# Will this change to a Trainium2 kernel pass its check?

The kernel runs 3 model parts in a row (tinyllama, hgrn, minicpm2) on the 8 cores of one Trainium2 chip. It is written with Tile and Bass and kept as a source tree under src/, which a build step joins into one file. The check builds it, runs it in the instruction-level simulator with the race detector on, and compares the outputs with a reference. The source before the change passes.

## The change

~~~diff
--- a/src/hgrn/plan.py
+++ b/src/hgrn/plan.py
@@ -7,10 +7,10 @@
     ("row3", 768, "gatesA", "gatesB", 2), ("gate_pre", 768, "gatesA", "gatesB", 2), ("gate_tanh", 768, "gatesA", "gatesB", 2),
     ("keep", 768, "gatesA", "gatesB", 4), ("leave", 768, "gatesA", "gatesB", 2), ("feed", 768, "gatesA", "gatesB", 4),
     ("lift2", 768, "gatesA", "gatesB", 2), ("side2", 384, "gatesA", "gatesB", 4), ("trail", 768, "gatesA", "gatesB", 4),
-    ("z", 384, "gatesA", "mix", 4), ("z_full", 3072, "upB", "proj2B"), ("z_half", 3456, "upB", "proj2B"),
-    ("xn2", 1536, "downB", "proj3", 2), ("xg2", 768, "downB", "mix", 2), ("xg2_allA", 6144, "upB", "proj3"), ("xg2_allB", 6144, "gatesB", "proj3"),
-    ("row4", 768, "mid", "proj3", 2), ("hid2", 1536, "mid", "proj3", 3),
-    ("part2", 6144, "up2", "up3", 2), ("recv2A", 6144, "gatesB", "proj3"), ("recv2T", 768, "gatesB", "proj3"), ("recv2D", 5376, "tail", "proj3"),
+    ("z", 384, "gatesA", "mix", 4), ("z_full", 3072, "upB", "tail"), ("z_half", 3456, "upB", "tail"), ("z_fullT", 384, "gatesB", "tail"), ("z_halfT", 448, "gatesB", "tail"),
+    ("xn2", 1536, "downB", "proj3", 3), ("xg2", 768, "downB", "mix", 3), ("xg2_allA", 6144, "upB", "proj3"), ("xg2_allT", 768, "gatesB", "proj3"), ("xg2_allD", 5376, "gatesB", "proj3"),
+    ("row4", 768, "mid", "proj3", 3), ("hid2", 1536, "mid", "proj3", 3),
+    ("part2", 6144, "up2", "up3", 2), ("recv2A", 6144, "gatesB", "proj3"), ("recv2T", 768, "gatesB", "proj3"), ("recv2D", 5376, "tail", "up3"),
     ("y1", 1536, "up2", "fin3"), ("x3", 100, "tail", "up3"), ("x3_all", 832, "gatesB", "qkv3"),
 ]
 def rows_192(name):
@@ -31,15 +31,14 @@
 def join_ends(cx):
     for t in cx.stream.arrived["wg2"]:
         cx.nc.scalar.copy(t[:, :, 192:256], t[:, :, 384:448])
-def _half(c):
-    every = [128, 8, 2 * c.n]
+def _part(c):
     return {
         "z": [("z_full", c.name, [128, 8, c.n], BF16), ("z_half", c.name, [128, 9, c.n], BF16)],
-        "xg2": [("xg2_all", c.name, every, BF16)],
+        "xg2": [("xg2_all", c.name, [128, 8, 2 * c.n], BF16)],
         "xg2 sums ": [("sums_all", "xg2" + c.name, [8, c.n], F32)],
-        "y1": [("dram", "y1" + c.name, [8, c.n // c.groups, c.groups * 256], BF16)],
+        "part2": [("recv2", c.name, [128, 8, 2 * c.n], BF16)],
     }
-EXCHANGES = {name + c.name: tiles for c in (A, B) for name, tiles in _half(c).items()}
-EXCHANGES |= {"part2" + c.name: [("recv2", c.name, [128, 8, 2 * c.n], BF16)] for c in (A, TAIL, BODY)}
+EXCHANGES = {name + c.name: tiles for c in (A, TAIL, BODY) for name, tiles in _part(c).items()}
+EXCHANGES |= {"y1" + c.name: [("dram", "y1" + c.name, [8, c.n // c.groups, c.groups * 256], BF16)] for c in (A, B)}
 EXCHANGES["x3"] = [("x3_all", "", [128, 8, 50], BF16)]
 
--- a/src/hgrn/project.py
+++ b/src/hgrn/project.py
@@ -1,10 +1,12 @@
 from src.common import matmul, residual
+from src.common.chunks import within
 from src.common.ctx import F32
 from src.tinyllama.project import send
-def run(cx, chunk, bank):
-    nc, y, n = cx.nc, cx["y0" + chunk.name], chunk.n
+def run(cx, chunk, whole, bank):
+    nc, n = cx.nc, chunk.n
+    y = cx["y0" + whole.name][:, :, within(chunk, whole)]
     ps = cx.bank([128, 2, n], F32, (bank,))
-    nc.tensor.matmul(ps[:], lhsT=cx["ident"][:], rhs=y[:], start=True, stop=False)
+    nc.tensor.matmul(ps[:], lhsT=cx["ident"][:], rhs=y, start=True, stop=False)
     for m in range(2):
         nc.tensor.matmul(ps[:, m], lhsT=cx["bias_o"][:, m * 128 : m * 128 + 128], rhs=cx["ones_row"][:, :n], start=False, stop=False)
     targets = [(ps[:, m], lambda k, m=m: cx.stream.ktile("wp2", k)[:, m * 128 : m * 128 + 128]) for m in range(2)]
--- a/src/hgrn/scan.py
+++ b/src/hgrn/scan.py
@@ -1,5 +1,6 @@
+from src.common.chunks import within
 from src.common.ctx import ALU, BF16, F32
-def run(cx, chunk):
+def run(cx, chunk, parts):
     nc, n, sent = cx.nc, chunk.n, []
     before = cx.live.get("trails", [None, None])
     trails = []
@@ -12,6 +13,8 @@
         sent.append(z)
         trails.append(trail)
     cx.live["trails"] = trails
-    cx.exchange.send_192("z" + chunk.name, cx["z_full" + chunk.name], cx["z_half" + chunk.name], sent[0][:], sent[1][:])
-    yield
+    for part in parts:
+        tokens, name = within(part, chunk), part.name
+        cx.exchange.send_192("z" + name, cx["z_full" + name], cx["z_half" + name], *(z[:, tokens] for z in sent))
+        yield
 
--- a/src/schedule.py
+++ b/src/schedule.py
@@ -15,8 +15,8 @@
     ("mixA", "mixB", "xg1A", "xg1B", "xg1 sums A", "xg1 sums B"),
     ("part1A", "y0gA", "y0g sums A"),
     ("zA", "part1B", "xg2A", "xg2 sums A", "y0gB", "y0g sums B"),
-    ("zB", "y0A", "xg2B", "xg2 sums B", "part2A", "y0B", "part2T", "x3"),
-    ("part2D", "m", "x4", "y1A", "y1B", "y2"),
+    ("zT", "xg2T", "xg2 sums T", "zD", "y0A", "part2T", "x3", "xg2D", "xg2 sums D", "part2A", "y0B"),
+    ("m", "x4", "part2D", "y1A", "y1B", "y2"),
 )
 ORDERED = {getattr(mybir.EngineType, e) for e in ("PE", "Activation", "DVE", "Pool", "SP")}
 ANY = tuple(range(7))
@@ -82,8 +82,8 @@
     go(up)
     cx.stream.feed("wgu2_rest")
     p2.join_ends(cx)
-    go(gates.run(cx, A, (0, 1, 2, 3, 4)), scan.run(cx, A))
-    down, projected = mlp1.down(cx, B, ANY), project2.run(cx, A, 6)
+    go(gates.run(cx, A, (0, 1, 2, 3, 4)), scan.run(cx, A, [A]))
+    down, projected = mlp1.down(cx, B, ANY), project2.run(cx, A, A, 6)
     go(down)
     turning = cache.turn(cx, lambda: cx.spare)
     cx.spare = (2, 3)
@@ -98,37 +98,38 @@
     gated = gates.run(cx, B, (0, 1, 2, 3, 4))
     cx.stream.hold(some(gated, 1))
     cx.stream.feed("wd2", "wq3")
-    go(gated, scan.run(cx, B))
+    go(gated)
+    sent = scan.run(cx, B, [TAIL, BODY])
+    some(sent, 1)
     qkv3.prepare(cx)
-    down, projected = mlp2.down(cx, A, ANY), project2.run(cx, B, 6)
-    some(up, 1)
     go(up)
-    some(down, 1)
+    projected, down = project2.run(cx, TAIL, B, 6), mlp2.down(cx, A, ANY)
+    some(projected, 1)
+    some(down, 2)
+    go(projected, sent)
+    some(down, 4)
     go(finish1.store(cx, A, 5))
-    some(down, 5)
-    some(projected, 1)
-    cx.spare = (2, 3)
-    some(turning, 4)
-    go(projected, down, finish1.store(cx, B, 5), turning)
-    tail = mlp2.few(cx, TAIL, B, mlp2.row(cx, B), (0, 1))
+    tail = mlp2.few(cx, TAIL, TAIL, mlp2.row(cx, TAIL), (0, 1))
     cx.stream.hold(some(tail, 1))
     cx.stream.feed("v_past", "wp3")
-    go(tail)
+    go(tail, turning, finish2.reduce(cx, TAIL, TAIL, 6))
+    projected = project2.run(cx, BODY, B, 5)
+    some(projected, 1)
+    go(projected, down, finish1.store(cx, B, 4))
 def minicpm2(cx):
-    body = (unit for stage in (mlp2.up(cx, BODY, B, (4, 5, 6)), mlp2.down(cx, BODY, (4, 5, 6))) for unit in stage)
-    go(finish2.reduce(cx, A, A, 6))
-    some(body, 1)
-    go(finish2.reduce(cx, TAIL, B, 6))
-    some(body, 1)
+    body = (unit for stage in (mlp2.up(cx, BODY, BODY, (4, 5, 6)), mlp2.down(cx, BODY, (4, 5, 6))) for unit in stage)
     asking = qkv3.run(cx)
     cx.stream.hold(some(asking, 1))
     cx.stream.feed("wgu3", "wd3")
+    go(mlp2.row(cx, BODY))
     some(body, 2)
     go(asking)
     scored = scores.run(cx)
     some(scored, 1)
-    go(body, scored, mix.run(cx))
-    go(project3.run(cx), finish2.store(cx, A, 4), finish2.reduce(cx, BODY, B, 5), finish2.store(cx, B, 0))
+    some(body, 2)
+    go(scored, mix.run(cx))
+    some(body, 6)
+    go(finish2.reduce(cx, A, A, 1), project3.run(cx), body, finish2.store(cx, A, 4))
     matmul.keep_warm(cx, 4096, 3)
-    go(mlp3.up(cx), mlp3.down(cx), finish3.run(cx))
+    go(mlp3.up(cx), finish2.reduce(cx, BODY, BODY, 1), finish2.store(cx, B, 2), mlp3.down(cx), finish3.run(cx))
 
~~~

## Review

The change splits the chunk-B exchanges of z and xg2 into TAIL and BODY and moves tile lifetimes in src/hgrn/plan.py. How does src/schedule.py order stages and group exchanges?

~~~text
$ cat -n src/schedule.py | sed -n '1,80p'
1	from concourse import bass, mybir
2	from src.common import arena, consts, matmul, vectors
3	from src.common.chunks import A, B, BODY, TAIL
4	from src.common.ctx import BF16, F32, Ctx
5	from src.common.exchange import Exchange
6	from src.common.stream import Stream
7	from src.common.weave import run as go, some
8	from src.tinyllama import plan as p1, inputs, qkv as qkv1, attention, project as project1, mlp as mlp1, finish as finish1
9	from src.hgrn import plan as p2, gates, scan, project as project2, mlp as mlp2, finish as finish2
10	from src.minicpm2 import plan as p3, cache, qkv as qkv3, scores, mix, project as project3, mlp as mlp3, finish as finish3
11	LOADS = p1.LOADS + p2.LOADS + p3.LOADS
12	BUFFERS = consts.BUFFERS + p1.BUFFERS + p2.BUFFERS + p3.BUFFERS + [b for load in LOADS for b in load.buffers()]
13	EXCHANGES = p1.EXCHANGES | p2.EXCHANGES | p3.EXCHANGES
14	GROUPS = (
15	    ("mixA", "mixB", "xg1A", "xg1B", "xg1 sums A", "xg1 sums B"),
16	    ("part1A", "y0gA", "y0g sums A"),
17	    ("zA", "part1B", "xg2A", "xg2 sums A", "y0gB", "y0g sums B"),
18	    ("zB", "y0A", "xg2B", "xg2 sums B", "part2A", "y0B", "part2T", "x3"),
19	    ("part2D", "m", "x4", "y1A", "y1B", "y2"),
20	)
21	ORDERED = {getattr(mybir.EngineType, e) for e in ("PE", "Activation", "DVE", "Pool", "SP")}
22	ANY = tuple(range(7))
23	def run(tc, ins, outs):
24	    places = arena.solve(BUFFERS)
25	    with tc.tile_pool(name="arena", bufs=1) as sbuf, tc.psum_pool(name="banks", bufs=1) as psum:
26	        cx = Ctx(tc, dict(ins), outs, sbuf, psum, places)
27	        owned = bass.ds((cx.pid % 6) * 256, 256)
28	        for name in ("hgrn_w_o", "minicpm2_w_o"):
29	            cx.ins[name + "_own"] = cx.ins[name][:, owned]
30	        cx.stream = Stream(cx, LOADS)
31	        with tc.manual_schedule(engines=ORDERED):
32	            start(cx)
33	            hgrn(cx, tinyllama(cx))
34	            minicpm2(cx)
35	            cx.exchange.finish()
36	def start(cx):
37	    consts.warm(cx)
38	    consts.identity(cx, "ident", BF16)
39	    consts.identity(cx, "ident32", F32)
40	    inputs.load_angles(cx)
41	    inputs.load(cx)
42	    cx.stream.feed("wo1")
43	    cx.stream.feed("wgu1", count=10)
44	    inputs.load_own(cx)
45	    vectors.load(cx)
46	    cx.stream.feed("wgu1")
47	    cx.exchange = Exchange(cx, [[(name, EXCHANGES[name]) for name in group] for group in GROUPS])
48	def tinyllama(cx):
49	    qkv1.run(cx)
50	    consts.build(cx)
51	    attention.run(cx, {1: lambda: attention.send(cx, A), 2: lambda: attention.send(cx, B)})
52	    vectors.turn(cx)
53	    gates.prepare(cx)
54	    p1.join_ends(cx)
55	    first, second = project1.run(cx, A, 0), project1.run(cx, B, 1)
56	    some(first, 1)
57	    some(second, 1)
58	    go(first, second)
59	    up, scale = mlp1.up_by_rows(cx, A), mlp1.row(cx, A)
60	    cx.stream.hold(some(up, 1))
61	    cx.stream.feed("wd1", "wg2", "wp2", "wgu2", "k_past")
62	    some(up, 6)
63	    some(scale, 1)
64	    some(up, 3)
65	    go(scale)
66	    some(up, 4)
67	    scale, down = mlp1.row(cx, B), mlp1.down(cx, A, ANY)
68	    some(scale, 1)
69	    go(up)
70	    up = mlp1.up(cx, B, early=True)
71	    some(up, 1)
72	    go(scale)
73	    some(up, 2)
74	    go(down)
75	    return up
76	def hgrn(cx, up):
77	    summed = finish1.reduce(cx, A, 6)
78	    some(up, 2)
79	    some(summed, 1)
80	    some(up, 1)
~~~

Those lines showed the exchange groups at 14 to 20. How does src/common/exchange.py assign semaphores, counts and waits to a group?

~~~text
$ cat -n src/common/exchange.py | sed -n '1,74p'
1	from concourse import mybir
2	from concourse.replica_groups import get_cc_xor_peer_info
3	from src.common.ctx import F32
4	GROUPS = [list(range(8))]
5	ARMS = 256
6	FROM_ALL = "recv3"
7	DRAM = "dram"
8	SLOTS = 64
9	ROWS = "R p f -> S p R f"
10	class Exchange:
11	    def __init__(self, cx, groups):
12	        self.cx, self.groups, self.at, self.todo, self.unread = cx, groups, -1, [], {}
13	        self._open_next()
14	    def _open_next(self):
15	        self.at += 1
16	        if self.at == len(self.groups):
17	            return
18	        cx, group = self.cx, self.groups[self.at]
19	        self.todo = [name for name, _ in group]
20	        self._settle()
21	        landing = [self._landing(*tile) for _, tiles in group for tile in tiles]
22	        slots = SLOTS if self.at == 0 else 2 * len(landing)
23	        self.opening = cx.tc.collective(replica_groups=GROUPS, shared_outs=landing, sems=slots, stream=f"group{self.at % 2}")
24	        self.cc = self.opening.__enter__()
25	        self.free = list(self.cc.sems)
26	    def _landing(self, buffer, chunk, shape, dtype):
27	        cx = self.cx
28	        if buffer != DRAM:
29	            tile = cx.tile(buffer, shape, dtype, chunk)
30	            if buffer == FROM_ALL:
31	                cx.nc.gpsimd.memset(tile[:], 0.0)
32	            return tile[:]
33	        cx.live[DRAM + chunk] = cx.nc.dram_tensor(f"landing_{chunk}", list(shape), dtype)
34	        return cx[DRAM + chunk][:, :, :]
35	    def _sent(self, name):
36	        assert self.todo.pop(0) == name, name
37	        if not self.todo:
38	            self.opening.__exit__(None, None, None)
39	            self._open_next()
40	    def _settle(self, loose=2):
41	        for key in list(self.unread)[: max(len(self.unread) - loose, 0)]:
42	            cc, slot, count, sources = self.unread.pop(key)
43	            cc.wait_inc(slot, count, acquire_for_writing=sources, block_collective=True)
44	    def finish(self):
45	        self._settle(0)
46	    def send(self, name, parts, form="repeat"):
47	        assert self.todo[0] == name, (self.todo, name)
48	        self._settle(3)
49	        cc, arrived, read = self.cc, self.free.pop(), self.free.pop()
50	        total = 0
51	        for dst, src, pattern in parts:
52	            total += cc.remote_dma_broadcast_einops(dst, src, remote_sem=arrived, local_sem=read, **{form: pattern})
53	        cc.wait_inc(arrived, total, acquire=[dst for dst, _, _ in parts])
54	        count = len(parts) * self.cx.nc.gpsimd.remote_dma_broadcast_local_sem_inc
55	        self.unread[name] = (cc, read, count, [src for _, src, _ in parts])
56	        self._sent(name)
57	    def send_192(self, name, full, half, sent_full, sent_half):
58	        self.send(name, [(full, sent_full, ROWS), (half[0:64, 1:9], sent_half, ROWS), (half[64:128, 0:8], sent_half, ROWS)])
59	    def send_words(self, name, dst, src):
60	        self.send(name, [(dst[:].bitcast(F32), src[:].bitcast(F32), ROWS)])
61	    def send_to_rank0(self, name, dst, slot, src):
62	        assert self.todo[0] == name, (self.todo, name)
63	        cx, cc, arrived = self.cx, self.cc, self.free.pop()
64	        for arm in cx.tc.SwitchCoreId([mybir.EngineType.Pool], n=ARMS):
65	            rank = arm.logical % 8
66	            peer = _route(arm, rank, 0)
67	            for to, what in zip(slot(rank), src):
68	                cc.remote_dma(to, what, remote_sem=arrived, pid=peer.peer_pid, routing_id=peer.peer_routing_id, dma_engine_mask=peer.peer_dma_mask)
69	            if rank == 0:
70	                engines = len(src) * sum(bin(_route(arm, r, 0).peer_dma_mask).count("1") for r in range(8))
71	                cc.wait_inc(arrived, engines, acquire=[dst])
72	        self._sent(name)
73	def _route(arm, sender, receiver):
74	    return get_cc_xor_peer_info(arm.logical - arm.logical % 8 + sender, sender ^ receiver, node_id_4=arm.node_id_4)
~~~

The schedule lines showed BUFFERS handed to arena.solve at line 24. How does src/common/arena.py turn the stage names of a lifetime into offsets, and what does it treat as overlapping?

~~~text
$ cat -n src/common/arena.py | sed -n '1,33p'
1	import random
2	from src.common.timeline import STAGE
3	LIMIT = 207 * 1024
4	ALIGN = 32
5	TRIES = 4000
6	def solve(buffers):
7	    rows = []
8	    for name, size, first, last, *slots in buffers:
9	        step, slots = -(-size // ALIGN) * ALIGN, slots[0] if slots else 1
10	        rows.append((step * slots, name, STAGE[first], STAGE[last], step, slots))
11	    assert len({r[1] for r in rows}) == len(rows), "two buffers share a name"
12	    tops = []
13	    for seed in range(TRIES):
14	        shuffle = random.Random(seed)
15	        weight = {r[1]: r[0] * (r[3] - r[2] + 2) * shuffle.uniform(0.4, 1.0) for r in rows}
16	        places, top = _place(sorted(rows, key=lambda r: (-weight[r[1]], r[1])))
17	        if top <= LIMIT:
18	            return places
19	        tops.append(top)
20	    raise AssertionError(f"no room: {min(tops)}; needed by stage {_needed(rows)}")
21	def _place(rows):
22	    placed, places = [], {}
23	    for total, name, first, last, step, slots in rows:
24	        at = 0
25	        for low, high in sorted((o, o + t) for o, t, f, l in placed if f <= last and first <= l):
26	            if at + total <= low:
27	                break
28	            at = max(at, high)
29	        placed.append((at, total, first, last))
30	        places[name] = (at, step, slots)
31	    return places, max(o + t for o, t, _, _ in placed)
32	def _needed(rows):
33	    return {stage: sum(r[0] for r in rows if r[2] <= n <= r[3]) for stage, n in STAGE.items()}
~~~

The stage names in src/hgrn/plan.py entries such as upB, tail and proj3 need an order. Which order does src/common/timeline.py set?

~~~text
$ cat -n src/common/timeline.py | sed -n '1,16p'
1	NAMES = (
2	    "in", "qkv", "attn", "proj",
3	    "upA",
4	    "upB",
5	    "gatesA",
6	    "downB",
7	    "mid",
8	    "gatesB",
9	    "up2",
10	    "proj2B",
11	    "tail",
12	    "qkv3", "scores", "mix", "proj3",
13	    "up3", "fin3",
14	)
15	STAGE = {name: n for n, name in enumerate(NAMES)}
16	FIRST, LAST = NAMES[0], NAMES[-1]
~~~

Tiles are reached as cx[name] in the changed lines of src/hgrn/project.py. How does src/common/ctx.py make a tile from a name, and how does it rotate copies and PSUM banks?

~~~text
$ cat -n src/common/ctx.py | sed -n '1,28p'
1	from concourse import mybir
2	BF16, F32, I32 = mybir.dt.bfloat16, mybir.dt.float32, mybir.dt.int32
3	ALU, ACT = mybir.AluOpType, mybir.ActivationFunctionType
4	BANK = 2048
5	class Ctx:
6	    def __init__(self, tc, ins, outs, sbuf, psum, places):
7	        self.tc, self.nc, self.ins, self.outs = tc, tc.nc, ins, outs
8	        self.sbuf, self.psum, self.places = sbuf, psum, places
9	        self.live, self.turns = {}, {}
10	        self.pid = self.nc.sync.partition_id()
11	    def tile(self, name, shape, dtype, chunk=""):
12	        place = name + chunk if name + chunk in self.places else name
13	        offset, step, slots = self.places[place]
14	        turn = self.turns.get(place, 0)
15	        self.turns[place] = turn + 1
16	        size = 2 if dtype == BF16 else 4
17	        for n in shape[1:]:
18	            size *= n
19	        assert size <= step, f"{name}: {size} bytes in a buffer of {step}"
20	        t = self.sbuf.tile(list(shape), dtype, offset=offset + (turn % slots) * step, name=f"{name}{turn}")
21	        self.live[name + chunk] = t
22	        return t
23	    def __getitem__(self, name):
24	        return self.live[name]
25	    def bank(self, shape, dtype, ring):
26	        turn = self.turns.get(ring, 0)
27	        self.turns[ring] = turn + 1
28	        return self.psum.tile(list(shape), dtype, offset=ring[turn % len(ring)] * BANK, name=f"bank{ring[turn % len(ring)]}")
~~~

ctx.py lines 11 to 22 place a tile in the buffer named with the chunk suffix if there is one, else in the buffer of the plain name, and take that buffer's slots in turn; timeline.py orders up2, proj2B, tail, qkv3. The hazards are slot reuse and the pop order of GROUPS. How does src/hgrn/mlp.py use row, few, up and down?

~~~text
$ cat -n src/hgrn/mlp.py | sed -n '1,61p'
1	from src.common import glu, matmul, norm
2	from src.common.chunks import within
3	from src.common.ctx import ACT, ALU, BF16, F32
4	from src.hgrn.config import D, KT, OWNERS
5	def row(cx, whole):
6	    return norm.gathered_row(cx, cx["sums_allxg2" + whole.name][:OWNERS], whole.groups, D, "row4", (7,), whole.name)
7	def up(cx, part, whole, ring, early=False):
8	    x = cx["xg2_all" + whole.name]
9	    tokens = within(part, whole)
10	    hid = cx.tile("hid2", [128, 4, part.n], BF16, part.name)
11	    ktiles = [(k, x[:, k // 2, (k % 2) * whole.n + tokens.start : (k % 2) * whole.n + tokens.stop]) for k in range(KT)]
12	    for i in range(4):
13	        ps = cx.bank([128, 2, part.n], F32, ring)
14	        for side, at in enumerate((i * 128, 512 + i * 128)):
15	            last = matmul.accumulate(cx, [(ps[:, side], lambda k, at=at: cx.stream.ktile("wgu2", k, "wgu2_rest")[:, at : at + 128])], ktiles)
16	        if early and i == 0:
17	            yield last
18	        glu.gated_pair(cx, ps[:], cx["row4" + whole.name][:, tokens], hid[:, i, :])
19	        yield
20	def down(cx, part, ring):
21	    nc, hid, n = cx.nc, cx["hid2" + part.name], part.n
22	    out = cx.tile("part2", [128, 8, 2, n], BF16)
23	    nc.gpsimd.memset(out[:, OWNERS:], 0.0)
24	    for s in range(OWNERS):
25	        ps = cx.bank([128, 2, n], F32, ring)
26	        for m in range(2):
27	            at = s * 256 + m * 128
28	            matmul.accumulate(cx, [(ps[:, m], lambda k, at=at: cx.stream.ktile("wd2", k)[:, at : at + 128])], [(k, hid[:, k, :]) for k in range(4)])
29	        (nc.scalar.copy if s % 2 else nc.vector.tensor_copy)(out[:, s], ps[:])
30	        yield
31	    _send(cx, part, out)
32	def _send(cx, part, out):
33	    recv = cx["recv2" + part.name]
34	    cx.exchange.send("part2" + part.name, [(recv[:], out[:].rearrange("p s m t -> p s (m t)"), "R p S f -> S p R f")], form="rearrange")
35	def few(cx, part, whole, scale, banks):
36	    nc, x, n, tokens = cx.nc, cx["xg2_all" + whole.name], part.n, within(part, whole)
37	    hid = cx.tile("hid2", [128, 4, n], BF16, part.name)
38	    ktiles = [(k, x[:, k // 2, (k % 2) * whole.n + tokens.start : (k % 2) * whole.n + tokens.stop]) for k in range(KT)]
39	    ps = cx.bank([128, 2, 4, n], F32, (banks[0],))
40	    for side in range(2):
41	        for i in range(4):
42	            at = side * 512 + i * 128
43	            last = matmul.accumulate(cx, [(ps[:, side, i], lambda k: cx.stream.ktile("wgu2", k, "wgu2_rest")[:, at : at + 128])], ktiles)
44	    yield last
45	    for _ in scale:
46	        pass
47	    row = cx["row4" + whole.name][:, tokens].unsqueeze(1).to_broadcast([128, 8, n])
48	    pre, side = cx.tile("pre", [128, 2, 4, n], F32), cx.tile("side", [128, 4, n], BF16)
49	    nc.vector.tensor_tensor(out=pre[:].rearrange("p s i t -> p (s i) t"), in0=ps[:].rearrange("p s i t -> p (s i) t"), in1=row, op=ALU.mult)
50	    nc.scalar.activation(out=side[:], in_=pre[:, 0], func=ACT.Silu)
51	    nc.vector.tensor_tensor(out=hid[:], in0=side[:], in1=pre[:, 1], op=ALU.mult)
52	    out = cx.tile("part2", [128, 8, 2, n], BF16)
53	    nc.gpsimd.memset(out[:, OWNERS:], 0.0)
54	    ps = cx.bank([128, OWNERS, 2, n], F32, (banks[1],))
55	    for s in range(OWNERS):
56	        for m in range(2):
57	            at = s * 256 + m * 128
58	            matmul.accumulate(cx, [(ps[:, s, m], lambda k: cx.stream.ktile("wd2", k)[:, at : at + 128])], [(k, hid[:, k, :]) for k in range(4)])
59	    nc.vector.tensor_copy(out[:, :OWNERS], ps[:])
60	    _send(cx, part, out)
61	    yield
~~~

finish2.reduce is called by the change with TAIL, TAIL and with BODY, BODY in place of a chunk B owner. What does src/hgrn/finish.py read from that second argument, and which exchanges does it send?

~~~text
$ cat -n src/hgrn/finish.py | sed -n '1,22p'
1	from src.common import norm, residual
2	from src.common.chunks import TAIL, within
3	from src.common.ctx import ACT, BF16, F32
4	from src.hgrn.config import OWNERS
5	def reduce(cx, part, whole, bank):
6	    y = cx.live.get("y1") or cx.tile("y1", [128, 2, 384], BF16)
7	    old = cx["xn2" + whole.name][:, :, within(part, whole)]
8	    residual.reduce_received(cx, cx["recv2" + part.name], old, y[:, :, part.lo : part.lo + part.n], (bank,))
9	    if part is TAIL:
10	        _send_tail(cx, y[:, :, part.lo : part.lo + part.n])
11	    yield
12	def _send_tail(cx, y):
13	    nc = cx.nc
14	    x3, sq = cx.tile("x3", [128, 50], BF16), cx.tile("sq", [128, 2, 24], BF16)
15	    nc.gpsimd.memset(x3[:, 48:50], 0.0)
16	    nc.vector.tensor_copy(x3[:, 0:48].rearrange("p (m t) -> p m t", m=2), y)
17	    nc.scalar.activation(out=sq[:], in_=y, func=ACT.Square)
18	    norm.square_sums(cx, sq[:], 1, x3[0:24, 48:50].bitcast(F32), (7,))
19	    cx.exchange.send_words("x3", cx["x3_all"], x3)
20	def store(cx, chunk, bank):
21	    residual.store(cx, "y1", cx["y1"][:, :, chunk.lo : chunk.lo + chunk.n], chunk, cx.outs[1], OWNERS, (bank,))
22	    yield
~~~

A hazard is the unsettled send of part2A when part2 turn 2 reuses its slot. The part2A question turns on what wait_inc with acquire_for_writing does to a source tile and what happens when its slot is taken first. Which lines of lib/concourse name acquire_for_writing?

~~~text
$ grep -rnE acquire_for_writing lib/concourse
(library or docs, not printed)
~~~

The grep pointed to tile.py lines 629 to 801, among other files. Which docs lines explain pool tiles placed by offset and an old tile's later use?

~~~text
$ grep -rnE '`offset=|offset=N|\.tile\(.*offset|(older|previous|earlier|old) tile|tile.{0,40}(shar|overlap).{0,30}bytes' docs
(library or docs, not printed)
~~~

The grep pointed to docs/trainium-docs/programming-models/02-tile.md lines 48 to 69 for tile offsets; line 48 has a tile's first write wait for the last use of tiles written earlier on its bytes. What do lines 44 to 72 say of a tile read after a later tile has taken its bytes?

~~~text
$ cat -n docs/trainium-docs/programming-models/02-tile.md | sed -n '44,72p'
(library or docs, not printed)
~~~

02-tile.md line 48 showed that a first write waits for the last use of tiles written earlier on those bytes, and line 62 that the compile stops at one instruction that reads a tile and writes another tile on the same bytes. That makes part2A's late wait decisive. Does tile.py count acquire_for_writing as a use of the source tile?

~~~text
$ cat -n lib/concourse/tile.py | sed -n '744,812p'
(library or docs, not printed)
~~~

Which lines of src/minicpm2 send an exchange or settle one?

~~~text
$ grep -rnE 'send|settle|"h4"|tile\("(side3|hid3|part3)|yield|^def |keep_warm' src/minicpm2
src/minicpm2/mix.py:5:def run(cx):
src/minicpm2/mix.py:17:    yield
src/minicpm2/mix.py:26:    yield
src/minicpm2/mix.py:27:    _send(cx, out)
src/minicpm2/mix.py:28:def _send(cx, out):
src/minicpm2/mix.py:39:    cx.exchange.send_192("m", cx["m_full"], cx["m_half"], mA[:], mB[:])
src/minicpm2/mlp.py:5:def up(cx):
src/minicpm2/mlp.py:7:    h, scale = gained(cx, cx["x4_all"], "minicpm2_g_m", "h4")
src/minicpm2/mlp.py:12:        yield
src/minicpm2/mlp.py:13:    side, hid = cx.tile("side3", [SEQS, HIDDEN], BF16), cx.tile("hid3", [SEQS, HIDDEN], BF16)
src/minicpm2/mlp.py:20:    yield
src/minicpm2/mlp.py:21:def down(cx):
src/minicpm2/mlp.py:28:    nc.scalar.mul(cx.tile("part3", [128, 384], BF16)[:], ps[:], DEPTH)
src/minicpm2/mlp.py:29:    yield
src/minicpm2/project.py:6:def run(cx):
src/minicpm2/project.py:12:    yield
src/minicpm2/project.py:21:    cx.exchange.send_words("x4", cx["x4_all"], x4)
src/minicpm2/project.py:22:    yield
src/minicpm2/plan.py:14:    ("h4", KT * 24 * 2, "up3", "up3"), ("side3", 960, "up3", "up3"), ("hid3", 960, "up3", "up3"), ("hidT3", 192, "up3", "up3"),
src/minicpm2/plan.py:18:def _past(name):
src/minicpm2/plan.py:24:def past(cx, name, b, k):
src/minicpm2/plan.py:26:def _down(ins, t):
src/minicpm2/finish.py:3:def run(cx):
src/minicpm2/finish.py:7:    cx.exchange.send_to_rank0("y2", recv[:], lambda r: [recv[rows, r] for rows in groups], [cx["part3"][rows] for rows in groups])
src/minicpm2/finish.py:22:    yield
src/minicpm2/cache.py:5:def turn(cx, ring):
src/minicpm2/cache.py:14:        yield
src/minicpm2/scores.py:4:def run(cx):
src/minicpm2/scores.py:12:    yield
src/minicpm2/qkv.py:4:def prepare(cx):
src/minicpm2/qkv.py:16:def gained(cx, gathered, gain, name):
src/minicpm2/qkv.py:24:def run(cx):
src/minicpm2/qkv.py:34:    yield last
src/minicpm2/qkv.py:36:def _rotate(cx, flat):
src/minicpm2/qkv.py:47:def _place(cx, turned):
~~~

tile.py lines 797 to 806 showed that wait_inc, on a slot that is not a kept semaphore, passes acquire_for_writing to Pool's remote_wait_inc, and the grep put the m and x4 sends at mix.py 39 and project.py 21. No line was read on how that call records its buffers or on go's interleaving. Does the check stop on the reused part2 slot?

## Verdict

1. The change splits z and xg2 of chunk B into TAIL and BODY, and moves part2A behind part2T and x3 in the group order.
2. part2 has two slots (hgrn/plan.py 13). down for A takes turn 0, few turn 1, BODY's down turn 2, which is A's slot again (ctx.py 14 to 20).
3. Before, part2A preceded part2T and x3, so _settle(2) at the next opening (exchange.py 20, 40 to 43) issued its wait_inc before BODY's down.
4. Now xg2 sums D and part2A are the last two in unread at that opening and stay there. The m send settles none. BODY's six down units then write turn 2, with the memset of mlp.py 23 first. The x4 send settles none, part2D settles xg2 sums D alone, and part2A waits until finish().
5. 02-tile.md 48 makes a first write wait for the last use of older tiles on its bytes. The late wait_inc on Pool names part2A's source (tile.py 797 to 806), so the Pool memset likely waits for a later Pool instruction: a cycle.
6. Open, placement unread: xn2 ends at proj3 but BODY's reduce (hgrn/finish.py 7) follows mlp3.up, where h4 starts (minicpm2/plan.py 14), likely also a cycle.

Forecast: deadlock.

## The check

~~~text
tile_stack_tinyllama_hgrn_minicpm2.py: 41 modules, 1421 lines
E   concourse.bass_interp.DeadlockException: Deadlock detected!
E   Tile part22_4143 (needed by I-4154, InstTensorCopy from src/hgrn/mlp.py:29) is waiting for a slot of tag 'offset=27712 bytes=5376 bufs=1 align_bytes=32' of pool 'arena' (bufs=1); live tiles on the bytes of that tag's free slots: part20_2536.
E   Tile bank5_4175 (needed by I-4176, InstMatmult from src/common/matmul.py:7) is waiting for a slot of tag 'offset=10240 bytes=2048 bufs=1 align_bytes=32' of pool 'banks' (bufs=1); all of that tag's slots are held by bank5_4145.
E   If the tiles on a line above must be live at the same time, raise bufs= for their tag or give some of them another tag.
E   If tiles on the same bytes must be live at the same time, give one of them other bytes, for example with offset= or a larger ring window.
Core 0 deadlocked waiting for tile slot part22_4143 (space=SB, bytes=688128, tag=Some("offset=27712 bytes=5376 bufs=1 align_bytes=32_arena_95")) in I-4154
Core 0 deadlocked waiting for tile slot part22_4143 (space=SB, bytes=688128, tag=Some("offset=27712 bytes=5376 bufs=1 align_bytes=32_arena_95")) in I-4164
Core 0 deadlocked waiting for tile slot bank5_4175 (space=PSUM, bytes=262144, tag=Some("offset=10240 bytes=2048 bufs=1 align_bytes=32_banks_98")) in I-4176
Core 0 deadlocked waiting for tile slot part22_4143 (space=SB, bytes=688128, tag=Some("offset=27712 bytes=5376 bufs=1 align_bytes=32_arena_95")) in I-4144
(cores stuck: [0]; every core's waits and its program are in check.log)
1 failed
~~~

## Finding the cause

The check stopped at the build: part2 turn 2, written at mlp.py line 29, waits for part20_2536, which is still live on its slot. Which lines of check.log tell what holds part20 or name its last user?

~~~text
$ grep -rnE 'part20|part22|remote_wait|RemoteWait|xn2|h4' check.log
115:Core 0, ins I-4256, InstRemoteWaitInc from src/common/exchange.py:53 deadlocked waiting for instruction I-4255, InstRemoteDMABroadcastHostgenTriggerAnt from src/common/exchange.py:52 to complete in instruction I-4256
116:Core 0, ins I-4257, InstRemoteWaitInc from src/common/exchange.py:43 deadlocked waiting for instruction I-4256, InstRemoteWaitInc from src/common/exchange.py:53 to start in instruction I-4257
124:Core 0, ins I-4258, InstRemoteDMABroadcastHostgenTriggerAnt from src/common/exchange.py:52 deadlocked waiting for instruction I-4257, InstRemoteWaitInc from src/common/exchange.py:43 to start in instruction I-4258
125:Core 0, ins I-4258, InstRemoteDMABroadcastHostgenTriggerAnt from src/common/exchange.py:52 deadlocked waiting for instruction I-4256, InstRemoteWaitInc from src/common/exchange.py:53 to start in instruction I-4258
126:Core 0, ins I-4259, InstRemoteWaitInc from src/common/exchange.py:53 deadlocked waiting for instruction I-4258, InstRemoteDMABroadcastHostgenTriggerAnt from src/common/exchange.py:52 to complete in instruction I-4259
149:Core 0, ins I-4269, BassTileSwitchBlock from src/common/exchange.py:64 deadlocked waiting for instruction I-4259, InstRemoteWaitInc from src/common/exchange.py:53 to start in instruction I-4269
150:Core 0, ins I-4558, BassTileSwitchBlock from src/common/residual.py:39 deadlocked waiting for instruction I-4487, InstRemoteWaitInc from src/common/exchange.py:71 to complete in instruction I-4558
151:Core 0, ins I-4558, BassTileSwitchBlock from src/common/residual.py:39 deadlocked waiting for instruction I-4462, InstRemoteWaitInc from src/common/exchange.py:71 to complete in instruction I-4558
152:Core 0, ins I-4558, BassTileSwitchBlock from src/common/residual.py:39 deadlocked waiting for instruction I-4415, InstRemoteWaitInc from src/common/exchange.py:71 to complete in instruction I-4558
153:Core 0, ins I-4558, BassTileSwitchBlock from src/common/residual.py:39 deadlocked waiting for instruction I-4412, InstRemoteWaitInc from src/common/exchange.py:71 to complete in instruction I-4558
154:Core 0, ins I-4558, BassTileSwitchBlock from src/common/residual.py:39 deadlocked waiting for instruction I-4365, InstRemoteWaitInc from src/common/exchange.py:71 to complete in instruction I-4558
155:Core 0, ins I-4558, BassTileSwitchBlock from src/common/residual.py:39 deadlocked waiting for instruction I-4340, InstRemoteWaitInc from src/common/exchange.py:71 to complete in instruction I-4558
156:Core 0, ins I-4558, BassTileSwitchBlock from src/common/residual.py:39 deadlocked waiting for instruction I-4293, InstRemoteWaitInc from src/common/exchange.py:71 to complete in instruction I-4558
157:Core 0, ins I-4558, BassTileSwitchBlock from src/common/residual.py:39 deadlocked waiting for instruction I-4397, InstRemoteWaitInc from src/common/exchange.py:71 to complete in instruction I-4558
[cut]
~~~

The order in which go drains its generators decides which send follows the BODY down units. How do go and some in src/common/weave.py advance several generators?

~~~text
$ cat -n src/common/weave.py | sed -n '1,9p'
1	def run(*stages):
2	    for stage in stages:
3	        for _ in stage:
4	            pass
5	def some(stage, units):
6	    out = None
7	    for _ in range(units):
8	        out = next(stage, None)
9	    return out
~~~

A cure by an early wait depends on every place that settles sends. Which lines of src/ call _settle or keep unread, and which use part2?

~~~text
$ grep -rnE '_settle|unread|"part2"|exchange\.' src
src/minicpm2/mix.py:39:    cx.exchange.send_192("m", cx["m_full"], cx["m_half"], mA[:], mB[:])
src/minicpm2/project.py:21:    cx.exchange.send_words("x4", cx["x4_all"], x4)
src/minicpm2/finish.py:7:    cx.exchange.send_to_rank0("y2", recv[:], lambda r: [recv[rows, r] for rows in groups], [cx["part3"][rows] for rows in groups])
src/schedule.py:35:            cx.exchange.finish()
src/common/exchange.py:12:        self.cx, self.groups, self.at, self.todo, self.unread = cx, groups, -1, [], {}
src/common/exchange.py:20:        self._settle()
src/common/exchange.py:40:    def _settle(self, loose=2):
src/common/exchange.py:41:        for key in list(self.unread)[: max(len(self.unread) - loose, 0)]:
src/common/exchange.py:42:            cc, slot, count, sources = self.unread.pop(key)
src/common/exchange.py:45:        self._settle(0)
src/common/exchange.py:48:        self._settle(3)
src/common/exchange.py:55:        self.unread[name] = (cc, read, count, [src for _, src, _ in parts])
src/common/residual.py:17:    cx.exchange.send(name + chunk.name, [(every[:], sent[:].rearrange("p m t -> p (m t)"), ROWS)])
src/common/residual.py:25:    cx.exchange.send(f"{name} sums {chunk.name}", [(cx["sums_all" + name + chunk.name][:], sums[:], "R p f -> S (R p) f")])
src/common/residual.py:36:    cx.exchange.send_to_rank0(name + chunk.name, every[:, :, :], lambda r: [every[r]], [own[:].rearrange("p g c -> p (g c)")])
src/tinyllama/mlp.py:56:    cx.exchange.send("part1" + chunk.name, [(recv[:], part[:].rearrange("p s m t -> p s (m t)"), "R p S f -> S p R f")], form="rearrange")
src/tinyllama/attention.py:59:    cx.exchange.send("mix" + chunk.name, [(cx["mix_all" + chunk.name][:], mixT[:].rearrange("p m t -> p (m t)"), ROWS)])
src/hgrn/mlp.py:22:    out = cx.tile("part2", [128, 8, 2, n], BF16)
src/hgrn/mlp.py:34:    cx.exchange.send("part2" + part.name, [(recv[:], out[:].rearrange("p s m t -> p s (m t)"), "R p S f -> S p R f")], form="rearrange")
src/hgrn/mlp.py:52:    out = cx.tile("part2", [128, 8, 2, n], BF16)
src/hgrn/plan.py:13:    ("part2", 6144, "up2", "up3", 2), ("recv2A", 6144, "gatesB", "proj3"), ("recv2T", 768, "gatesB", "proj3"), ("recv2D", 5376, "tail", "up3"),
src/hgrn/plan.py:39:        "part2": [("recv2", c.name, [128, 8, 2 * c.n], BF16)],
src/hgrn/finish.py:19:    cx.exchange.send_words("x3", cx["x3_all"], x3)
src/hgrn/scan.py:18:        cx.exchange.send_192("z" + name, cx["z_full" + name], cx["z_half" + name], *(z[:, tokens] for z in sent))
~~~

The new order runs mlp3.up before the BODY reduce that reads xn2, whose buffer ends at proj3. Where does src/minicpm2/mlp.py write the tiles that start at up3?

~~~text
$ cat -n src/minicpm2/mlp.py | sed -n '1,29p'
1	from src.common import transpose
2	from src.common.ctx import ACT, ALU, BF16, F32
3	from src.minicpm2.config import DEPTH, HIDDEN, KT, SEQS
4	from src.minicpm2.qkv import gained
5	def up(cx):
6	    nc = cx.nc
7	    h, scale = gained(cx, cx["x4_all"], "minicpm2_g_m", "h4")
8	    gate, lift = (cx.bank([SEQS, HIDDEN], F32, (n,)) for n in (4, 5))
9	    for k in range(KT):
10	        for ps, at in ((gate, 0), (lift, HIDDEN)):
11	            nc.tensor.matmul(ps[:], lhsT=h[:, k // 2, k % 2, :], rhs=cx.stream.ktile("wgu3", k)[:, at : at + HIDDEN], start=k == 0, stop=k == KT - 1)
12	        yield
13	    side, hid = cx.tile("side3", [SEQS, HIDDEN], BF16), cx.tile("hid3", [SEQS, HIDDEN], BF16)
14	    nc.scalar.activation(out=side[:], in_=gate[:], func=ACT.Silu, scale=scale[:])
15	    nc.vector.scalar_tensor_tensor(out=hid[:], in0=lift[:], scalar=scale[:], in1=side[:], op0=ALU.mult, op1=ALU.mult)
16	    ps = cx.bank([120, 4, SEQS], BF16, (6,))
17	    for k in range(4):
18	        transpose.to_bank(cx, ps[:, k, :], [(0, hid[:, k * 120 : k * 120 + 120])])
19	    nc.vector.tensor_copy(cx.tile("hidT3", [120, 4, SEQS], BF16)[:], ps[:])
20	    yield
21	def down(cx):
22	    nc, hid = cx.nc, cx["hidT3"]
23	    ps = cx.bank([128, 384], F32, (0,))
24	    nc.vector.memset(ps[:], 0.0)
25	    for i in range(4):
26	        for k in range(4):
27	            nc.tensor.matmul(ps[32 * i : 32 * i + SEQS, :], lhsT=hid[:, k, :], rhs=cx.stream.ktile("wd3", k)[:, i * 384 : i * 384 + 384], start=k == 0, stop=k == 3)
28	    nc.scalar.mul(cx.tile("part3", [128, 384], BF16)[:], ps[:], DEPTH)
29	    yield
~~~

The generator body of minicpm2 is called with different unit counts in the changed file. Which call first runs BODY's down, and after which send?

~~~text
$ cat -n src/schedule.py | sed -n '96,135p'
96	    go(summed, scale)
97	    some(up, 1)
98	    gated = gates.run(cx, B, (0, 1, 2, 3, 4))
99	    cx.stream.hold(some(gated, 1))
100	    cx.stream.feed("wd2", "wq3")
101	    go(gated)
102	    sent = scan.run(cx, B, [TAIL, BODY])
103	    some(sent, 1)
104	    qkv3.prepare(cx)
105	    go(up)
106	    projected, down = project2.run(cx, TAIL, B, 6), mlp2.down(cx, A, ANY)
107	    some(projected, 1)
108	    some(down, 2)
109	    go(projected, sent)
110	    some(down, 4)
111	    go(finish1.store(cx, A, 5))
112	    tail = mlp2.few(cx, TAIL, TAIL, mlp2.row(cx, TAIL), (0, 1))
113	    cx.stream.hold(some(tail, 1))
114	    cx.stream.feed("v_past", "wp3")
115	    go(tail, turning, finish2.reduce(cx, TAIL, TAIL, 6))
116	    projected = project2.run(cx, BODY, B, 5)
117	    some(projected, 1)
118	    go(projected, down, finish1.store(cx, B, 4))
119	def minicpm2(cx):
120	    body = (unit for stage in (mlp2.up(cx, BODY, BODY, (4, 5, 6)), mlp2.down(cx, BODY, (4, 5, 6))) for unit in stage)
121	    asking = qkv3.run(cx)
122	    cx.stream.hold(some(asking, 1))
123	    cx.stream.feed("wgu3", "wd3")
124	    go(mlp2.row(cx, BODY))
125	    some(body, 2)
126	    go(asking)
127	    scored = scores.run(cx)
128	    some(scored, 1)
129	    some(body, 2)
130	    go(scored, mix.run(cx))
131	    some(body, 6)
132	    go(finish2.reduce(cx, A, A, 1), project3.run(cx), body, finish2.store(cx, A, 4))
133	    matmul.keep_warm(cx, 4096, 3)
134	    go(mlp3.up(cx), finish2.reduce(cx, BODY, BODY, 1), finish2.store(cx, B, 2), mlp3.down(cx), finish3.run(cx))
~~~

weave.py drains generators in turn, so line 131 of schedule.py first runs BODY's down, after the m send, and no other file calls _settle; mlp3.up writes its tiles before line 134's BODY reduce. Does check.log show any tile other than part2 turn 2 and bank 5 waiting for a slot?

~~~text
$ grep -rnE 'waiting for (a slot|tile slot)|live tiles|xn2|h4[0-9]|finish|I-4143|I-4144' check.log
90:Core 0, ins I-4243, InstMemset from src/minicpm2/project.py:14 deadlocked waiting for instruction I-4144, InstMemset from src/hgrn/mlp.py:23 to start in instruction I-4243
117:Core 0, ins I-4258, InstRemoteDMABroadcastHostgenTriggerAnt from src/common/exchange.py:52 deadlocked waiting for instruction I-4144, InstMemset from src/hgrn/mlp.py:23 to complete in instruction I-4258
1013:Core 0, ins I-6078, InstMatmult from src/minicpm2/finish.py:10 deadlocked waiting for instruction I-5544, InstRemoteWaitInc from src/common/exchange.py:71 to complete in instruction I-6078
1014:Core 0, ins I-6078, InstMatmult from src/minicpm2/finish.py:10 deadlocked waiting for instruction I-5132, InstRemoteWaitInc from src/common/exchange.py:71 to complete in instruction I-6078
1015:Core 0, ins I-6078, InstMatmult from src/minicpm2/finish.py:10 deadlocked waiting for instruction I-5066, InstRemoteWaitInc from src/common/exchange.py:71 to complete in instruction I-6078
1016:Core 0, ins I-6078, InstMatmult from src/minicpm2/finish.py:10 deadlocked waiting for instruction I-5280, InstRemoteWaitInc from src/common/exchange.py:71 to complete in instruction I-6078
1017:Core 0, ins I-6078, InstMatmult from src/minicpm2/finish.py:10 deadlocked waiting for instruction I-5107, InstRemoteWaitInc from src/common/exchange.py:71 to complete in instruction I-6078
1018:Core 0, ins I-6078, InstMatmult from src/minicpm2/finish.py:10 deadlocked waiting for instruction I-5041, InstRemoteWaitInc from src/common/exchange.py:71 to complete in instruction I-6078
1019:Core 0, ins I-6078, InstMatmult from src/minicpm2/finish.py:10 deadlocked waiting for instruction I-5214, InstRemoteWaitInc from src/common/exchange.py:71 to complete in instruction I-6078
1020:Core 0, ins I-6078, InstMatmult from src/minicpm2/finish.py:10 deadlocked waiting for instruction I-5396, InstRemoteWaitInc from src/common/exchange.py:71 to complete in instruction I-6078
1021:Core 0, ins I-6078, InstMatmult from src/minicpm2/finish.py:10 deadlocked waiting for instruction I-5330, InstRemoteWaitInc from src/common/exchange.py:71 to complete in instruction I-6078
1022:Core 0, ins I-6078, InstMatmult from src/minicpm2/finish.py:10 deadlocked waiting for instruction I-5223, InstRemoteWaitInc from src/common/exchange.py:71 to complete in instruction I-6078
1023:Core 0, ins I-6078, InstMatmult from src/minicpm2/finish.py:10 deadlocked waiting for instruction I-5371, InstRemoteWaitInc from src/common/exchange.py:71 to complete in instruction I-6078
1024:Core 0, ins I-6078, InstMatmult from src/minicpm2/finish.py:10 deadlocked waiting for instruction I-5874, InstRemoteWaitInc from src/common/exchange.py:71 to complete in instruction I-6078
1025:Core 0, ins I-6078, InstMatmult from src/minicpm2/finish.py:10 deadlocked waiting for instruction I-5940, InstRemoteWaitInc from src/common/exchange.py:71 to complete in instruction I-6078
[cut]
~~~

The shown lines of check.log name BODY's part2 memset I-4144 and what waits behind it, and list no slot wait of another tile; whether h4 would wait on xn2 they do not show. The cut leaves that open. Does a wait for part2A ahead of BODY's down free the slot?

The build names part22, turn 2 of part2 (mlp.py 22), waiting for bytes still held by part20, turn 0, the source of part2A. part2 has two slots, and few took turn 1. The change's new GROUPS line of schedule.py puts part2A after part2T, x3, xg2D and xg2 sums D, so _settle(2) at the opening after y0B leaves xg2 sums D and part2A in unread. The m send adds a third entry and settles none. some(body, 6) at schedule.py 131 then writes turn 2, while the wait_inc of exchange.py 43 that ends part20's use is traced in finish(), later on Pool than the memset I-4144. Before the change, part2T and x3 followed part2A, so the opening settled it first.

~~~diff
--- a/src/schedule.py
+++ b/src/schedule.py
@@ -128,6 +128,7 @@
     some(scored, 1)
     some(body, 2)
     go(scored, mix.run(cx))
+    cx.exchange._settle(1)
     some(body, 6)
     go(finish2.reduce(cx, A, A, 1), project3.run(cx), body, finish2.store(cx, A, 4))
     matmul.keep_warm(cx, 4096, 3)
~~~

The two waits for xg2 sums D and part2A now stand on Pool before BODY's down, so part20 should be released and the slot deadlock should go. The kernel likely passes; the remaining risk is a second slot wait in which h4 lies on the bytes of xn2, which BODY's reduce reads after mlp3.up.

~~~text
tile_stack_tinyllama_hgrn_minicpm2.py: 41 modules, 1422 lines
Relative error of output 0 in the simulator: 4.647e-03
Relative error of output 1 in the simulator: 6.338e-03
Relative error of output 2 in the simulator: 6.594e-03
1 passed
~~~

## Why

In src/hgrn/plan.py part2 has two slots, so BODY's down (turn 2) takes the slot of chunk A's down (turn 0). In the new GROUPS of src/schedule.py part2A follows part2T, x3, xg2D and xg2 sums D, so `_settle(2)` in src/common/exchange.py at the next opening leaves it in `unread`. The m send settles nothing, and the wait_inc naming part2A's source is traced only in `finish()`, after BODY's writes. The build deadlocked: part22 waited for a slot on whose bytes part20 was live. With `_settle(1)` before `some(body, 6)` the check passed, which bears this out; that call also moves the wait for xg2 sums D, so the run does not isolate part2A's wait.

In these runs the build failed with part2A's wait_inc traced after BODY's first part2 write, and the check passed with it traced before, as it also was in the source before the change.

Read before the verdict: src/schedule.py:1-80, src/common/exchange.py:1-74, src/common/arena.py:1-33, src/common/timeline.py:1-16, src/common/ctx.py:1-28, src/hgrn/mlp.py:1-61, src/hgrn/finish.py:1-22, docs/trainium-docs/programming-models/02-tile.md:44-72, lib/concourse/tile.py:744-812.
